# Will this change to a Trainium2 kernel pass its check?

The kernel runs 3 model parts in a row (nomic, lumina, bloom560) on the 8 cores of one Trainium2 chip. It is written with Tile and Bass and kept as a source tree under src/, which a build step joins into one file. The check builds it, runs it in the instruction-level simulator with the race detector on, and compares the outputs with a reference. The source before the change passes.

## The change

~~~diff
--- a/src/common/glu.py
+++ b/src/common/glu.py
@@ -62,9 +62,10 @@
             mark = core.dve.by(v.tensor_mul(out[:, cols], half, gate[32 * j:32 * j + rows, cols]))
     bank.give(mark)
     return mark
-def copy_out(core, on_act, out, ps, done):
+def copy_out(core, on_act, out, ps, *done):
     if on_act:
-        return core.on_act(out, ps, "Copy", (done,))
-    done.wait(core.nc.vector)
+        return core.on_act(out, ps, "Copy", done)
+    for m in done:
+        m.wait(core.nc.vector)
     return core.dve.by(core.nc.vector.tensor_copy(out, ps))
 
--- a/src/lumina/ffn.py
+++ b/src/lumina/ffn.py
@@ -73,6 +73,7 @@
     t, pe = core.t, core.nc.tensor
     ready.wait(pe)
     core.stream.need(pe, "l_d0", "l_d1")
+    core.stream.need(core.nc.vector, "l_m5")
     units = core.l_units.view
     mark = two_halves(core, core.side.next(), NEXT, [t["l_hidb"][:, m, :] for m in range(EARLY)],
                       lambda cols: [units["d", m // 2][:, m % 2, cols] for m in range(EARLY)], t["l_bparts"][0:NEXT, :], t["l_m5"])
--- a/src/lumina/fold.py
+++ b/src/lumina/fold.py
@@ -52,14 +52,4 @@
         last = core.dve.by(v.tensor_mul(t["l_bias"][:, 1, m:m + 1], t["l_bias"][:, 0, m:m + 1], gains[m]))
     core.banks.slot[6].give(last)
     last.wait(core.nc.scalar)
-def gate_row(core, n):
-    t, pe, q = core.t, core.nc.tensor, n % 3
-    j, out = ((2, t["l_m2"]), (5, t["l_m5"]))[n // 3]
-    bank = core.banks.slot[(4, 5)[n % 2]]
-    ps = bank.take(pe)
-    for i in range(4):
-        col = KD * j + 4 * q + i
-        lhsT = t["l_modb"][:, col:col + 1].to_broadcast([128, 128])
-        inst = core.nc.tensor.matmul(ps[:, 128 * i:128 * (i + 1)], lhsT=lhsT, rhs=core.c["ident"], start=True, stop=True)
-    bank.give(core.on_act(out[:, 512 * q:512 * (q + 1)], ps, "Copy", (core.pe.by(inst),)))
 
--- a/src/lumina/mod.py
+++ b/src/lumina/mod.py
@@ -1,4 +1,5 @@
-from src.common.mm import accumulate
+from src.common.banks import half_words
+from src.common.mm import accumulate, transposes
 from src.lumina.config import KD, MODS
 def condition(core):
     return core.on_act(core.t["l_scond"][:, :], core.params.col("l_cond", 0, KD), "Silu", (core.params.ready,))
@@ -24,4 +25,15 @@
     for i, j in enumerate((1, 4)):
         core.dve.by(v.tensor_scalar_add(t["l_plus"][:, i, :], flat[:, KD * j:KD * (j + 1)], 1.0))
     return core.dve.by(v.tensor_copy(t["l_modb"][:, :], flat))
+def rows(core, bank):
+    t, pe = core.t, core.nc.tensor
+    ps = half_words(bank.take(pe))[0:8 * MODS, 0:128]
+    core.mod_ready.wait(pe)
+    done = core.pe.by(transposes(core, [(ps, t["l_modb"][:, :])]))
+    mark = core.on_act(t["l_rows"][:, :], ps, "Copy", (done,))
+    bank.give(mark)
+    core.row_stored = core.stream.load("l_rows", core.dram["l_rows"][:, :], t["l_rows"][:, :], [mark])
+def gate(core, j, after):
+    row = core.dram["l_rows"][KD * j:KD * (j + 1), :].flatten().unsqueeze(0)
+    core.stream.load(f"l_m{j}", core.t[f"l_m{j}"][:, :], row.to_broadcast([128, 128 * KD]), [core.row_stored, *after])
 
--- a/src/lumina/out_proj.py
+++ b/src/lumina/out_proj.py
@@ -6,7 +6,7 @@
 OUT, TURNED = (0, 1, 4, 5), (6, 7, 2, 3)
 def gate(core, k):
     wo, v = core.t["l_wo"], core.nc.vector
-    core.stream.need(v, f"l_wo{k}")
+    core.stream.need(v, "l_m2", f"l_wo{k}")
     core.gated[k] = core.dve.by(v.tensor_mul(wo[:, k, :], wo[:, k, :], core.t["l_m2"][:, :]))
 def project(core, arrived):
     t, pe, v = core.t, core.nc.tensor, core.nc.vector
--- a/src/lumina/plan.py
+++ b/src/lumina/plan.py
@@ -64,6 +64,7 @@
     a.life = (L_ATT, L_OUT)
     a.take("l_mixA", [128, T], BF16)
     a.take("l_mixB", [64, T], BF16)
+    Region(core, F1 + 7680, WO, (N_FFN, N_FIN)).take("l_rows", [8 * MODS, 128], BF16)
     Region(core, F1 + 3072, WO, (L_QKV, L_OUT)).take("l_mixT", [128, KD, BLOCK], BF16)
     b = Region(core, F2, P, (L_OUT, L_FIN))
     b.take("l_x2", [128, D], F32)
--- a/src/nomic/flow.py
+++ b/src/nomic/flow.py
@@ -46,7 +46,7 @@
     prep.turn_x(core, core.banks.ring(5, 6, 7, 3))
     came = prep.share_x(core, exchange, [core.dve.mark(), core.act.mark()])
     n_qkv.gather_single(core)
-    ready = [prep.tables(core, side) for side in range(2)]
+    ready = prep.tables(core, 0)
     bulk(core, came)
     lengths = n_bound.Lengths(core, core.t["n_squares_at"], core.banks.slot[4])
     rope = Rope(core, core.t["n_rope_at"], UNIT, "halves", core.banks.ring(0, 1), core.banks.ring(2), lengths=lengths)
@@ -57,8 +57,9 @@
         m.wait(pe)
     core.warm(core.banks.slot[4], 5)
     rope.project(jobs[0])
-    prep.turn_tables(core, core.banks.ring(2, 3), 0, ready[0])
+    prep.turn_tables(core, core.banks.ring(2, 3), 0, ready)
     rope.project(jobs[1])
+    ready = prep.tables(core, 1)
     core.cast()
     core.mark_all(pe, v)
     att = n_att.bound(core)
@@ -70,7 +71,7 @@
             lengths.sums(1)
         rope.run(job, 1)
         if i == 0:
-            prep.turn_tables(core, core.banks.ring(6, 7), 1, ready[1])
+            prep.turn_tables(core, core.banks.ring(6, 7), 1, ready)
             core.act.mark().wait(v)
         if i == 1:
             n_bound.stretch(core)
@@ -122,13 +123,15 @@
     fold.begin()
     fold.weights(2)
     main_came = n_ffn.sibling(core, exchange, hid)
+    l_mod.rows(core, core.banks.slot[4])
+    l_mod.gate(core, 5, [])
     l_bound.stretch(core)
     l_bound.lengths(core)
     core.l_stretched.wait(v)
     core.l_spread = l_prep.spread(core)
     fold.weights(4)
     core.stream.quiet(main_came)
-    core.l_units.fetch([("d", 0), ("d", 1), ("g", 1), ("g", 2)], [fed])
+    core.l_units.fetch([("d", 0), ("d", 1)], [fed])
     core.pin_table()
     x1.wait(pe)
     y_main = n_fin.normalize(core, 0, MAIN, "main", *n_ffn.own(core, "main", main_came))
@@ -150,8 +153,6 @@
         if i == 2:
             l_fold.keep_biases(core)
             core.l_bounded = l_bound.decide(core, core.banks.slot[5])
-        for n in range(2 * i - 6, 2 * i - 4) if i > 2 else ():
-            l_fold.gate_row(core, n)
         if i == 4:
             y_rest = n_fin.normalize(core, 1, REST, "rest", *n_ffn.own_rest(core, rest_came))
     core.kt_ready = turned[-4:]
@@ -160,7 +161,8 @@
     core.l_padded = l_att.surround(core, exchange, [*core.now(), *lefts])
     y_came = n_fin.gather(core, exchange, [y_main, y_rest, *far])
     core.stream.hold(*far)
+    l_mod.gate(core, 2, [tables[-1][2]])
     l_in.out_projection(core, core.now())
-    core.l_units.load(5, [*core.kt_ready, y_rest, *lefts])
+    core.l_units.load(7, [*core.kt_ready, y_rest, *lefts])
     return own, near, far, y_came
 
--- a/src/nomic/prep.py
+++ b/src/nomic/prep.py
@@ -1,4 +1,5 @@
 from src.common.banks import half_words
+from src.common.glu import copy_out
 from src.common.mm import strided, transposes
 from src.nomic.config import BLOCK, D, KD, MAIN, REST
 def _places(side, tile):
@@ -11,12 +12,12 @@
         return core.dve.by(core.nc.vector.tensor_copy(out, in_))
     return core.on_act(out, in_, "Copy", (done,))
 def tables(core, side):
-    v, cs, x = core.nc.vector, core.t["n_cs"], core.t["n_x_nat"]
-    core.stream.need(v, f"tables{side}")
+    cs, x = core.t["n_cs"], core.t["n_x_nat"]
+    core.stream.need(core.nc.scalar if side else core.nc.vector, f"tables{side}")
     for n in range(2):
         out = x[:, 5 * side:5 * side + 5, D + 128 * n:D + 128 * (n + 1)].rearrange("p t (r c) -> p t r c", c=32)
-        core.dve.by(v.tensor_copy(out, cs[:, n, 5 * side:5 * side + 5, :].unsqueeze(2).to_broadcast([128, 5, 4, 32])))
-    return core.dve.mark()
+        mark = copy_out(core, side, out, cs[:, n, 5 * side:5 * side + 5, :].unsqueeze(2).to_broadcast([128, 5, 4, 32]))
+    return mark
 def turn_x(core, ring):
     t, pe = core.t, core.nc.tensor
     for tile in range(5):
--- a/src/schedule.py
+++ b/src/schedule.py
@@ -29,6 +29,7 @@
     core = Core(tc, ins)
     nc = tc.nc
     core.dram["n_y0"] = nc.dram_tensor("n_y0", [T, D], BF16)
+    core.dram["l_rows"] = nc.dram_tensor("l_rows", [72, 128], BF16)
     for s, (_, n) in enumerate(STORES):
         core.dram[f"l_y1{s}"] = nc.dram_tensor(f"l_y1{s}", [1024, n], BF16)
     region = Region(core, LOW, W, (N_PREP, END))
~~~

## Review

The diff replaces gate_row by a DRAM round trip through l_rows and later loads of l_m2 and l_m5. Starting from those names, this search asks where the tiles l_m2, l_m5, l_rows and l_modb are placed, who writes or reads them, and where mod_ready, gate_row and the stream's hold and quiet calls appear in src.

~~~text
$ grep -rnE 'l_m2|l_m5|l_rows|l_modb|mod_ready|gate_row|row_stored|l_scond|copy_out|l_mod\b|stream\.(hold|quiet)' src
src/bloom/flow.py:20:    core.stream.hold(came.left)
src/bloom/cache.py:2:from src.common.glu import copy_out
src/bloom/cache.py:21:    mark = copy_out(core, on_act, out, ps, done)
src/bloom/out.py:2:from src.common.glu import copy_out, two_halves
src/bloom/out.py:67:        core.stored.setdefault("b_out", []).append(copy_out(core, j, t["b_out"][:, cols], ps, done))
src/common/glu.py:65:def copy_out(core, on_act, out, ps, done):
src/nomic/flow.py:12:from src.lumina import mod as l_mod
src/nomic/flow.py:33:    core.stream.quiet(came)
src/nomic/flow.py:98:    core.stream.quiet(arrived[-1])
src/nomic/flow.py:104:    scond = l_mod.condition(core)
src/nomic/flow.py:114:        fold.came = l_mod.share(core, exchange, bank, columns, l_mod.matvec(core, columns, scond))
src/nomic/flow.py:115:        core.stream.quiet(came)
src/nomic/flow.py:130:    core.stream.quiet(main_came)
src/nomic/flow.py:154:            l_fold.gate_row(core, n)
src/nomic/flow.py:162:    core.stream.hold(*far)
src/nomic/ffn.py:1:from src.common.glu import copy_out, first_tiles, tile
src/nomic/ffn.py:42:        marks.append(copy_out(core, True, t["n_part_main"][:, HALF * j:HALF * (j + 1)], ps, done))
src/lumina/handover.py:2:from src.common.glu import copy_out
src/lumina/handover.py:19:        marks.append(copy_out(core, j == 0, t["l_xnT"][:, 0, ks, :], ps, done))
src/lumina/flow.py:61:    core.stream.quiet(*arrived)
src/lumina/flow.py:69:    core.stream.quiet(came, next_came)
src/lumina/flow.py:78:    core.stream.quiet(parts_came)
src/lumina/plan.py:22:    Region(core, P_TABLES, S, (N_FIN, L_ATT)).take("l_m2", [128, D], BF16)
src/lumina/plan.py:25:    low.take("l_m5", [128, D], BF16)
src/lumina/plan.py:49:    s.take("l_scond", [128, KD], BF16)
src/lumina/plan.py:53:    s.take("l_modb", [128, 8 * MODS], BF16)
src/lumina/mod.py:4:    return core.on_act(core.t["l_scond"][:, :], core.params.col("l_cond", 0, KD), "Silu", (core.params.ready,))
src/lumina/mod.py:10:        inst = accumulate(core, ps[:, m:m + 1], [(t["l_wmod"][:, k, 128 * m:128 * (m + 1)], t["l_scond"][:, k:k + 1]) for k in range(KD)])
src/lumina/mod.py:19:    return exchange.post("l_mod", moves, [mark])
src/lumina/mod.py:26:    return core.dve.by(v.tensor_copy(t["l_modb"][:, :], flat))
src/lumina/fold.py:13:        core.mod_ready = mod.vectors(core, self.came)
src/lumina/fold.py:25:        mark = core.on_act(tmp.view, raw[:, :, KX + k, :], "Copy", (core.mod_ready,), scale=plus[:, 0, KX + k:KX + k + 1])
src/lumina/fold.py:34:    raw, mod0 = t["l_wraw"], t["l_modb"]
src/lumina/fold.py:36:    core.mod_ready.wait(pe)
src/lumina/fold.py:55:def gate_row(core, n):
src/lumina/fold.py:57:    j, out = ((2, t["l_m2"]), (5, t["l_m5"]))[n // 3]
src/lumina/fold.py:62:        lhsT = t["l_modb"][:, col:col + 1].to_broadcast([128, 128])
src/lumina/finish.py:16:    gated = core.dve.by(v.tensor_mul(slot.view[:, 0:n], ps, t["l_m5"][:, cols]))
src/lumina/ffn.py:3:from src.common.glu import copy_out, first_tiles, tile, two_halves
src/lumina/ffn.py:78:                      lambda cols: [units["d", m // 2][:, m % 2, cols] for m in range(EARLY)], t["l_bparts"][0:NEXT, :], t["l_m5"])
(45 lines in all)
~~~

The search placed l_m2 at src/lumina/plan.py:22, l_m5 at line 25 and l_modb at line 53, with readers in src/lumina/finish.py:16 and src/lumina/ffn.py:78; the hold and quiet calls are in flow files. From the plan.py lines, this look asks which bytes and life spans those tiles have, and what else lies near F1 + 7680.

~~~text
$ cat -n src/lumina/plan.py | sed -n '1,80p'
1	from src.common.arena import Region
2	from src.common.core import BF16, F32
3	from src.common.layout import END, F1, F2, FFN_STATE, KEYS, P, P_FOLDED, P_MOD, P_TABLES, P_WORK, S, W, WO
4	from src.common.norms import Moments
5	from src.common.stages import L_ATT, L_FFN, L_FIN, L_OUT, L_QKV, N_ATT, N_FFN, N_FIN, N_OUT, N_PREP, N_QKV
6	from src.lumina import bound
7	from src.lumina.config import BLOCK, D, EARLY, FT, HEADS, KD, KX, MODS, NEXT, PAIR, T
8	def place(core, low):
9	    w = Region(core, W, W + 9 * 6144, None)
10	    for i, first in enumerate((N_FFN, N_FFN, N_FIN, N_FIN, N_FIN, N_FIN, N_FFN, L_QKV, L_QKV)):
11	        w.take(f"l_kept{i}" if i < 2 else f"l_unit{i - 2}", [128, 3072], BF16, (first, L_FFN))
12	    w = Region(core, FFN_STATE + 18432, F2, (L_FFN, L_FFN))
13	    for i in range(7, 10):
14	        w.take(f"l_unit{i}", [128, 3072], BF16)
15	    Region(core, WO, F2, (L_QKV, L_OUT)).take("l_wo", [128, KD, D], BF16)
16	    Region(core, P, P_FOLDED, (N_PREP, N_FFN)).take("l_wraw", [128, 3, KD, 64 * HEADS], BF16)
17	    Region(core, P_FOLDED, P_MOD, (N_FFN, L_QKV)).take("l_wf", [128, KX, 3 * 64 * HEADS], BF16)
18	    Region(core, P_MOD, P_TABLES, (N_PREP, N_OUT)).take("l_wmod", [128, KD, MODS * 128], BF16)
19	    low.take("l_cs", [128, 2, T // 128, 32], BF16)
20	    e = Region(core, P_TABLES, S, (N_PREP, N_ATT))
21	    e.take("l_nat", [128, T // 128, 256], BF16, (N_PREP, N_FFN))
22	    Region(core, P_TABLES, S, (N_FIN, L_ATT)).take("l_m2", [128, D], BF16)
23	    e.life = (N_QKV, L_QKV)
24	    e.take("l_tabT", [128, 2, T], BF16)
25	    low.take("l_m5", [128, D], BF16)
26	    Region(core, P_WORK, S, (N_FFN, N_FFN)).take("l_fold", [128, 2, 3, 64 * HEADS], F32)
27	    Region(core, P_WORK, S, (N_FIN, N_FIN)).take("l_xn", [128, D // 2], BF16)
28	    Region(core, P_MOD, P_WORK, (N_FIN, L_QKV)).take("l_xnT", [128, 8, KX, BLOCK], BF16)
29	    core.t["l_rope_at"] = Region(core, P_WORK, P_TABLES, (L_QKV, L_QKV))
30	    at = W + 9 * 6144, F1 + 6144, P_WORK, P_WORK + 3072, P_WORK + 9216
31	    *core.t["l_probs_at"], core.t["l_sums_at"] = [Region(core, a, a + 2048, (L_ATT, L_ATT)) for a in at]
32	    o = Region(core, P_WORK, P_WORK + 10400, (L_OUT, L_OUT))
33	    o.take("l_xn2", [128, D], BF16)
34	    o.at += 3072
35	    Region(core, o.at, S, (L_FIN, L_FIN)).take("l_gated_y", [128, 512], F32)
36	    o.take("l_h2T_own", [128, KD, BLOCK], BF16, (L_OUT, L_FFN))
37	    e = Region(core, P + 16384, P_WORK, (L_OUT, L_FIN))
38	    e.take("l_h2b", [128, KD, NEXT], BF16)
39	    e.take("l_x2b", [128, 8, NEXT], F32)
40	    e.take("l_bparts", [128, 1024], BF16)
41	    e.take("b_oparts", [128, 1024], BF16)
42	    e.take("l_x2b_own", [128, 8, NEXT], F32)
43	    e.take("l_h2b_own", [128, KD, NEXT], BF16)
44	    e.life = (L_FFN, L_FIN)
45	    e.take("l_hidb", [128, EARLY, NEXT], BF16)
46	    e.take("l_silu", [128, 2, PAIR + NEXT], BF16)
47	    core.t["spare"] = e
48	    s = Region(core, S, END, (N_PREP, L_FIN))
49	    s.take("l_scond", [128, KD], BF16)
50	    s.take("l_modc", [128, MODS], F32)
51	    s.take("l_modT", [128, 8, MODS], F32)
52	    s.take("l_plus", [128, 2, KD], F32)
53	    s.take("l_modb", [128, 8 * MODS], BF16)
54	    s.take("l_bias", [128, 2, 3], F32)
55	    s.take("l_vbias", [1, 64 * HEADS], BF16)
56	    s.take("l_ones", [1, 128], BF16)
57	    core.t["l_mo"] = [Moments(s, f"l_mo{i}", 4) for i in range(2)]
58	    core.t["small"] = s
59	    bound.place(core, s)
60	    a = Region(core, F2, P, (L_QKV, L_ATT))
61	    a.take("l_KT", [128, HEADS, T], BF16)
62	    a.take("l_QT", [128, HEADS, T], BF16)
63	    a.take("l_V", [128, T // 128, HEADS, 128], BF16)
64	    a.life = (L_ATT, L_OUT)
65	    a.take("l_mixA", [128, T], BF16)
66	    a.take("l_mixB", [64, T], BF16)
67	    Region(core, F1 + 3072, WO, (L_QKV, L_OUT)).take("l_mixT", [128, KD, BLOCK], BF16)
68	    b = Region(core, F2, P, (L_OUT, L_FIN))
69	    b.take("l_x2", [128, D], F32)
70	    b.life = (L_OUT, L_FFN)
71	    b.take("l_h2T", [128, KD, BLOCK], BF16)
72	    b.take("l_H", [128, KD, PAIR + NEXT], BF16)
73	    g = Region(core, FFN_STATE, FFN_STATE + 18432, (L_FFN, L_FIN))
74	    g.take("l_rs", [128, D], BF16)
75	    g.take("l_y", [128, D], BF16)
76	    g.take("l_hidT", [128, FT, PAIR], BF16)
77	    g.take("l_part", [128, D], BF16)
~~~

The lines place l_m2 at P_TABLES for N_FIN to L_ATT, l_m5 in low, and l_probs_at at F1 + 6144 in L_ATT. The src/nomic/flow.py hunks move tables, gate and unit loads; this look asks in which order streams, tables, x_nat and fold run around them.

~~~text
$ cat -n src/nomic/flow.py | sed -n '90,167p'
90	    core.padded.wait(pe)
91	    fork = Fork(core, core.t["n_bound"]["flag"][:, :], [decided])
92	    free = [*core.now(), came.left]
93	    n_in.matrix(core, "up", 0, free)
94	    small(core)
95	    l_in.modulation(core, (8,))
96	    att.guard(fork, [])
97	    arrived = n_att.send(core, exchange, att.run(n_att.UNITS, [valued], on_dve=range(4)))
98	    core.stream.quiet(arrived[-1])
99	    for name in ("gate", "up"):
100	        n_in.matrix(core, name, 1, free)
101	    tiles = n_out.begin(core, arrived)
102	    core.params.turn(core.banks.slot[4])
103	    core.params.ready.wait(act)
104	    scond = l_mod.condition(core)
105	    core.pin_table()
106	    tiles = n_out.project(core, tiles, arrived)
107	    marks = n_out.normalize(core, tiles)
108	    came = n_out.send(core, exchange, marks)
109	    core.l_units = l_ffn.Units(core)
110	    x1 = n_out.natural(core)
111	    fold = l_fold.Fold(core)
112	    def modulate(bank):
113	        columns = bank.view[:, UNIT:]
114	        fold.came = l_mod.share(core, exchange, bank, columns, l_mod.matvec(core, columns, scond))
115	        core.stream.quiet(came)
116	        for half in range(2):
117	            n_in.down(core, free, half)
118	        l_in.projections(core)
119	        b_cache.load_keys(core, core.now())
120	    hid = n_ffn.hidden(core, marks, came, modulate)
121	    fed = core.pe.mark()
122	    fold.begin()
123	    fold.weights(2)
124	    main_came = n_ffn.sibling(core, exchange, hid)
125	    l_bound.stretch(core)
126	    l_bound.lengths(core)
127	    core.l_stretched.wait(v)
128	    core.l_spread = l_prep.spread(core)
129	    fold.weights(4)
130	    core.stream.quiet(main_came)
131	    core.l_units.fetch([("d", 0), ("d", 1), ("g", 1), ("g", 2)], [fed])
132	    core.pin_table()
133	    x1.wait(pe)
134	    y_main = n_fin.normalize(core, 0, MAIN, "main", *n_ffn.own(core, "main", main_came))
135	    banks = core.banks.ring(6, 0)
136	    turned = [b_cache.turn(core, banks, two, True) for two in (4, 5)]
137	    xn = l_hand.normalize(core, y_main)
138	    rest_came = n_ffn.share_rests(core, exchange, n_ffn.rests(core))
139	    tables = l_prep.turn(core, core.banks.ring(1, 2))
140	    core.warm(core.banks.slot[4], 4)
141	    own = l_hand.turn(core, (core.banks.slot[4], core.banks.slot[5]), xn)
142	    near = l_hand.share_near(core, exchange, own)
143	    far = l_hand.share_far(core, exchange, near)
144	    l_prep.keep(core, tables)
145	    banks, biases = core.banks.ring(3, 0, 2, 1), l_fold.biases(core)
146	    for i, two in enumerate((6, 7, 3, 2, 1, 0)):
147	        turned.append(b_cache.turn(core, banks, two, i in (3, 5)))
148	        for _ in range(2) if i < 3 else ():
149	            next(biases, None)
150	        if i == 2:
151	            l_fold.keep_biases(core)
152	            core.l_bounded = l_bound.decide(core, core.banks.slot[5])
153	        for n in range(2 * i - 6, 2 * i - 4) if i > 2 else ():
154	            l_fold.gate_row(core, n)
155	        if i == 4:
156	            y_rest = n_fin.normalize(core, 1, REST, "rest", *n_ffn.own_rest(core, rest_came))
157	    core.kt_ready = turned[-4:]
158	    rest_came.left.wait(v)
159	    lefts = [main_came.left, rest_came.left, *(m.left for m in arrived)]
160	    core.l_padded = l_att.surround(core, exchange, [*core.now(), *lefts])
161	    y_came = n_fin.gather(core, exchange, [y_main, y_rest, *far])
162	    core.stream.hold(*far)
163	    l_in.out_projection(core, core.now())
164	    core.l_units.load(5, [*core.kt_ready, y_rest, *lefts])
165	    return own, near, far, y_came
~~~

The fold order shows l_units.fetch, tables, keep, the biases and y_rest between the new rows store and the new l_m2 load. The diff calls stream.load, need, hold and quiet; this look asks which queue and semaphore each load uses and what a need on the vector engine waits for.

~~~text
$ cat -n src/common/stream.py | sed -n '1,70p'
1	from src.common.sems import Count
2	class Stream:
3	    def __init__(self, tc, eng, name, ring, landed):
4	        self.tc, self.eng, self.issued, self.landed = tc, eng, 0, landed
5	        self.counts = [Count(tc, f"{name}{i}") for i in range(ring)]
6	    def load(self, name, out, in_, after=()):
7	        count = self.counts[self.issued % len(self.counts)]
8	        self.issued += 1
9	        count.wait(self.eng, count.n)
10	        for m in after:
11	            m.wait(self.eng)
12	        mark = count.by(self.eng.dma_start(out=out, in_=in_), 16)
13	        self.landed.setdefault(name, []).append(mark)
14	        return mark
15	    def group(self, name, pairs):
16	        count = Count(self.tc, name)
17	        self.landed[name] = [[count.by(self.eng.dma_start(out=out, in_=in_), 16) for out, in_ in pairs][-1]]
18	    def hold(self, *marks):
19	        for m in marks:
20	            m.wait(self.eng)
21	    def quiet(self, *posts):
22	        self.hold(*posts, *(p.left for p in posts))
23	    def need(self, eng, *names):
24	        for name in names:
25	            for m in self.landed[name]:
26	                m.wait(eng)
~~~

Lines 6 to 14 of stream.py make each load wait on its engine for the earlier load of its ring count, then for its marks. Open hazards: l_rows bytes reused before the store ends, l_m2 over tables still being read, l_unit slots refilled early, l_m5 read early. From the quiet calls in src/lumina/flow.py, this look asks who runs ahead of gating and ffn.

~~~text
$ cat -n src/lumina/flow.py | sed -n '22,100p'
22	        valued.append(l_qkv.value(core, vring, next(tiles)))
23	    def begin(chunk, first, *marks):
24	        for ms in (first, marks):
25	            for m in ms:
26	                m.wait(pe)
27	            value()
28	        rope.flush()
29	        for job in jobs[chunk]:
30	            rope.open(job)
31	    begin(0, own, near[0])
32	    near[1].wait(pe)
33	    for job in jobs[0][:2]:
34	        rope.run(job)
35	        value()
36	    rope.run(jobs[0][2])
37	    begin(1, [far[0]])
38	    far[1].wait(pe)
39	    for i, job in enumerate(jobs[1]):
40	        rope.run(job)
41	        if i < 2:
42	            value()
43	    keyed = core.dve.mark()
44	    while len(valued) < 8:
45	        value()
46	    turned = rope.flush()
47	    for m in far:
48	        m.wait(v)
49	    core.warm(core.banks.slot[7], 3)
50	    for m in (core.l_padded, keyed):
51	        m.wait(pe)
52	    b_cache.values(core, core.now())
53	    att.guard(fork, [turned])
54	    gates = [partial(l_out.gate, core, k) for ks in l_att.ORDER for k in ks]
55	    for f in gates[:3]:
56	        f()
57	    scaled = att.run(l_att.UNITS, valued, [[], [], [], gates[3:6], gates[6:8], gates[8:]], on_dve=range(3), late=(2, [turned]))
58	    arrived, attended = l_att.send(core, exchange, scaled), core.now()
59	    x2 = l_out.project(core, arrived)
60	    projected = core.pe.mark()
61	    core.stream.quiet(*arrived)
62	    b_cache.up(core, attended)
63	    b_cache.down(core, [projected, y_came.left])
64	    marks = l_out.normalize(core, x2)
65	    came, next_came = l_out.share(core, exchange, marks)
66	    l_out.keep(core, arrived, x2)
67	    joined = l_out.join(core, came, next_came)
68	    b_att.prepare(core)
69	    core.stream.quiet(came, next_came)
70	    core.l_units.load(3, [projected])
71	    b_att.loads(core)
72	    b_cache.projections(core, [*core.now(), y_came.left])
73	    l_ffn.start(core)
74	    l_ffn.first(core, core.l_units, marks, came, joined)
75	    x2_came = l_out.share_x2(core, exchange)
76	    l_ffn.hidden(core, core.l_units, range(2, EARLY))
77	    parts_came = l_ffn.early(core, exchange, core.dve.mark())
78	    core.stream.quiet(parts_came)
79	    core.l_units.load(2)
80	    steps = bloom.layer(core, exchange, parts_came, x2_came)
81	    between = lambda: next(steps, None)
82	    hid = l_ffn.hidden(core, core.l_units, range(6, FT), between)
83	    hid.wait(pe)
84	    states, pieces = [], len(l_ffn.PIECES)
85	    for q in range(pieces):
86	        while len(states) < min(pieces, max(q + 2, 3)):
87	            states.append(l_ffn.sibling(core, exchange, len(states), between))
88	        l_fin.piece(core, exchange, *l_ffn.own(core, states[q], between))
89	    for _ in steps:
90	        pass
91	    b_out.total(core, core.b_came)
~~~

Line 55 runs gates[:3] on the vector engine ahead of att.run, after att.guard(fork, [turned]); the gates may order row_stored before probs over F1 + 6144. Starting from l_probs_at in plan.py and units in the diff, this search asks which lines use those regions, the F1 offset, and the stream's engine and ring.

~~~text
$ grep -rnE 'probs_at|sums_at|\bF1\b|Stream\(|class Units|class Fork|class Region|def guard|P_TABLES|P_WORK|\bKD =|\bMODS|KD, MODS' src
src/bloom/config.py:2:KD = D // 128
src/bloom/plan.py:3:from src.common.layout import F1, F2, KEYS, P, P_WORK, S, WO
src/bloom/plan.py:7:    Region(core, KEYS, F1, (L_QKV, B_ATT)).take("b_KT", [128, B, PAST], BF16)
src/bloom/plan.py:9:    for i, at in enumerate((F2 + 15104, P_WORK + 4608)):
src/bloom/plan.py:11:    Region(core, P_WORK, P_WORK + 6144, (L_FFN, END)).take("b_wqkv", [128, 3, KD, 128], BF16)
src/bloom/plan.py:12:    a = Region(core, P_WORK + 9216, S, (L_FFN, END))
src/bloom/plan.py:17:    Region(core, F1, WO, (L_FFN, END)).take("b_wd", [128, FT, D], BF16)
src/common/arena.py:18:class Region:
src/common/core.py:17:        self.stream, self.front = Stream(tc, nc.sync, "stream", 12, landed), Stream(tc, nc.scalar, "front", 12, landed)
src/common/fork.py:3:class Fork:
src/common/layout.py:1:LOW, W, A, F1, WO, F2, P, S, END = 16512, 26624, 70400, 101248, 109568, 146432, 169728, 226304, 229368
src/common/layout.py:4:P_WORK = P_MOD + 12288
src/common/layout.py:5:P_TABLES = P_MOD + 27648
src/common/layout.py:7:KEYS = F1 - 16384
src/common/attention.py:25:    def guard(self, fork, ready):
src/nomic/config.py:2:KD = D // 128
src/nomic/plan.py:3:from src.common.layout import A, F1, F2, P, P_FOLDED, P_MOD, W, WO
src/nomic/plan.py:18:    a = Region(core, A, F1, (N_PREP, N_FIN))
src/nomic/plan.py:31:                                          (F1 + 6144, "n_rest_high", [REST, D // 2], F32, N_FIN)):
src/nomic/plan.py:33:    e = Region(core, F1, F2 + 1024, (N_PREP, N_QKV))
src/nomic/plan.py:46:    core.t["n_sums_at"] = Region(core, k.at, P, (N_QKV, N_ATT))
src/nomic/plan.py:47:    f = Region(core, F1, WO, (N_FIN, L_OUT))
src/nomic/attention.py:14:    att = Attention(core, "n_att", t["n_att_at"], [t["n_att_at"]] * 4, t["n_sums_at"], OWN, UNIT, T, (0, 2, 4), (6, 7))
src/lumina/config.py:9:MODS = 9
src/lumina/plan.py:3:from src.common.layout import END, F1, F2, FFN_STATE, KEYS, P, P_FOLDED, P_MOD, P_TABLES, P_WORK, S, W, WO
src/lumina/plan.py:7:from src.lumina.config import BLOCK, D, EARLY, FT, HEADS, KD, KX, MODS, NEXT, PAIR, T
src/lumina/plan.py:18:    Region(core, P_MOD, P_TABLES, (N_PREP, N_OUT)).take("l_wmod", [128, KD, MODS * 128], BF16)
src/lumina/plan.py:20:    e = Region(core, P_TABLES, S, (N_PREP, N_ATT))
src/lumina/plan.py:22:    Region(core, P_TABLES, S, (N_FIN, L_ATT)).take("l_m2", [128, D], BF16)
src/lumina/plan.py:26:    Region(core, P_WORK, S, (N_FFN, N_FFN)).take("l_fold", [128, 2, 3, 64 * HEADS], F32)
src/lumina/plan.py:27:    Region(core, P_WORK, S, (N_FIN, N_FIN)).take("l_xn", [128, D // 2], BF16)
src/lumina/plan.py:28:    Region(core, P_MOD, P_WORK, (N_FIN, L_QKV)).take("l_xnT", [128, 8, KX, BLOCK], BF16)
src/lumina/plan.py:29:    core.t["l_rope_at"] = Region(core, P_WORK, P_TABLES, (L_QKV, L_QKV))
src/lumina/plan.py:30:    at = W + 9 * 6144, F1 + 6144, P_WORK, P_WORK + 3072, P_WORK + 9216
src/lumina/plan.py:31:    *core.t["l_probs_at"], core.t["l_sums_at"] = [Region(core, a, a + 2048, (L_ATT, L_ATT)) for a in at]
src/lumina/plan.py:32:    o = Region(core, P_WORK, P_WORK + 10400, (L_OUT, L_OUT))
src/lumina/plan.py:37:    e = Region(core, P + 16384, P_WORK, (L_OUT, L_FIN))
src/lumina/plan.py:50:    s.take("l_modc", [128, MODS], F32)
src/lumina/plan.py:51:    s.take("l_modT", [128, 8, MODS], F32)
src/lumina/plan.py:53:    s.take("l_modb", [128, 8 * MODS], BF16)
(46 lines in all)
~~~

Layout gives F1 = 101248 and WO = 109568; the search shows nomic/plan.py:31 and line 47 over F1 in N_FIN, plus guard in src/common/attention.py; how the engines write l_probs was not shown. From that guard line, this look asks who writes and frees the probs regions, and which engines wait before the first write.

~~~text
$ cat -n src/common/attention.py | sed -n '22,101p'
22	        self.scaled, self.exps, self.products = [], {}, {}
23	    def bind(self, KT, QT, V, dest):
24	        self.KT, self.QT, self.V, self.dest = KT, QT, V, dest
25	    def guard(self, fork, ready):
26	        with fork.body():
27	            for m in ready:
28	                m.wait(self.core.nc.tensor)
29	            self._maxima()
30	    def _maxima(self):
31	        core, pe, v, act = self.core, self.core.nc.tensor, self.core.nc.vector, self.core.nc.scalar
32	        pes, dves, acts = (Count(core.tc, f"{self.name}_max_{eng}") for eng in ("pe", "dve", "act"))
33	        wide, rows = core.banks.wide(*self.firsts), Ring(Slot(core.banks.slot[b].view) for b in self.banks)
34	        for slot, b in zip(rows.slots, self.banks):
35	            slot.give(*core.banks.slot[b].owed)
36	        for h in range(3):
37	            for q in range(self.query_tiles):
38	                for p in range(self.parts):
39	                    slot = wide.next()
40	                    pair = slot.take(pe)
41	                    for b in range(2):
42	                        at = (2 * p + b) * self.width
43	                        inst = accumulate(core, pair[:, b, 0:self.width], [(self.QT[:, h, 128 * q:128 * (q + 1)], self.KT[:, h, at:at + self.width])])
44	                    pes.by(inst).wait(v)
45	                    slot.give(dves.by(v.tensor_reduce(self.part[:, h, q, p:p + 1], pair[:, :, 0:self.width], mybir.AxisListType.XY, mybir.AluOpType.max)))
46	            dves.mark().wait(v)
47	            dves.by(v.tensor_reduce(self.top[:, h, :], self.part[:, h, :, :], mybir.AxisListType.X, mybir.AluOpType.max)).wait(pe)
48	            for first in range(0, self.query_tiles, BANK // 128):
49	                last = min(first + BANK // 128, self.query_tiles)
50	                slot = rows.next()
51	                bank = slot.take(pe)
52	                for q in range(first, last):
53	                    at = 128 * (q - first)
54	                    inst = pe.matmul(bank[0:1, at:at + 128], lhsT=self.top[:, h, q:q + 1], rhs=core.c["ident"], start=True, stop=True)
55	                pes.by(inst).wait(act)
56	                out, in_ = self.QT[MAXROW, h, 128 * first:128 * last], bank[0:1, 0:128 * (last - first)]
57	                slot.give(acts.by(act.activation(out, in_, mybir.ActivationFunctionType.Copy)))
58	        acts.mark().wait(pe)
59	    def run(self, units, valued, beside=(), on_dve=(), late=((), ())):
60	        self.units, self.valued, self.on_dve, n = units, valued, on_dve, self.tiles // 2
61	        steps = [(u, s) for u in range(len(units)) for s in range(n)]
62	        self.wide = self.core.banks.wide(*self.firsts)
63	        for i in range(len(steps) + LAG + 2):
64	            if i < len(steps):
65	                for m in late[1] if steps[i] == (late[0], 0) else ():
66	                    m.wait(self.core.nc.tensor)
67	                self._scores(*steps[i])
68	            if LAG <= i < len(steps) + LAG:
69	                if i >= len(steps):
70	                    self._fill(2 * (i + 1 - len(steps)))
71	                self._product(*steps[i - LAG])
72	            u, s = divmod(i - LAG - 1, n)
73	            if s == n - 1 and u >= 0:
74	                self._normalize(u)
75	                for f in beside[u] if u < len(beside) else ():
76	                    f()
77	        self.core.banks.unwide(self.wide)
78	        return self.scaled
79	    def _fill(self, n):
80	        slot, zeros = self.wide.next(), self.core.t["zeros"]
81	        ps = slot.take(self.core.nc.tensor)[:, 0, :]
82	        for _ in range(n):
83	            inst = self.core.nc.tensor.matmul(ps, lhsT=zeros[:, 0:128], rhs=zeros[:, :], start=True, stop=True)
84	        slot.give(self.core.pe.by(inst))
85	    def _scores(self, u, s):
86	        core, (h, j) = self.core, self.units[u]
87	        slot = self.wide.next()
88	        pair = slot.take(core.nc.tensor)
89	        for b in range(2):
90	            kt = 2 * s + b
91	            inst = accumulate(core, pair[:, b, 0:self.unit], [(self.KT[:, h, 128 * kt:128 * (kt + 1)], self.QT[:, h, self.unit * j:self.unit * (j + 1)])])
92	        p, done = self.probs.next(), core.pe.by(inst)
93	        p.take(core.nc.scalar)
94	        mark = core.on_act(p.view[:, :, :], pair[:, :, 0:self.unit], "Exp", (done,), scale=SCALE)
95	        slot.give(mark)
96	        self.exps[u, s] = p, mark
97	    def _product(self, u, s):
98	        core, h = self.core, self.units[u][0]
99	        p, mark = self.exps.pop((u, s))
100	        bank = core.banks.slot[self.banks[u % 2]]
101	        ps = (bank.view if s else bank.take(core.nc.tensor))[:, 0:self.unit]
~~~

Lines 92 to 96 show the Exp on the scalar engine writing a probs slot after a tensor-engine mark and p.take, with no wait on row_stored there. From stream.py load and need, this search asks which loads an engine awaits between the rows store and that Exp, and which engine issues exchange posts.

~~~text
$ grep -rnE 'stream\.(load|need|group)\(|front\.(load|need|group)|nc\.(sync|gpsimd)|def (now|mark_all|post|body|rows|on_act|fetch|surround|keep_biases)\b' src
src/bloom/attention.py:18:    core.stream.load("b_alibi", t["b_alibi"][:, :], table[:, :].to_broadcast([128, PAST]), after)
src/bloom/attention.py:19:    core.stream.load("b_slope", t["b_slope"][:, :], core.ins["bloom560_slope"].unsqueeze(0).to_broadcast([128, 2]), after)
src/bloom/attention.py:22:    core.stream.need(v, "b_alibi", "b_slope")
src/bloom/attention.py:78:    core.stream.need(pe, "b_V")
src/bloom/cache.py:10:            core.stream.load("b_K", core.t[f"b_K{i}"][:, :, h, :], _keys(core.ins["bloom560_k_past"], 8 * i, 8, h), after)
src/bloom/cache.py:13:    core.stream.need(pe, "b_K")
src/bloom/cache.py:27:            core.stream.load("b_V", core.t["b_V"][:, first:first + 8, h, :], _keys(core.ins["bloom560_v_past"], first, 8, h), after)
src/bloom/cache.py:29:    core.stream.load("b_bias", core.t["b_bias"][:, :], core.ins["bloom560_b_down"].unsqueeze(0), after)
src/bloom/cache.py:30:    core.stream.load("b_wo", core.t["b_wo"][:, :], core.ins["bloom560_w_o"], after)
src/bloom/cache.py:32:        core.stream.load("b_wqkv", core.t["b_wqkv"][:, i, :, :], core.ins[f"bloom560_w_{name}"].rearrange("(p k) c -> p k c", k=KD), after)
src/bloom/cache.py:34:    core.stream.load("b_wu", core.t["b_wu"][:, :, :], core.ins["bloom560_w_up"].rearrange("(p k) c -> p k c", k=KD), after)
src/bloom/cache.py:36:    core.stream.load("b_wd", core.t["b_wd"][:, :, :], core.ins["bloom560_w_down"].rearrange("(k p) c -> p k c", p=128), after)
src/bloom/qkv.py:19:    core.stream.need(pe, "b_wqkv")
src/bloom/out.py:9:    core.stream.need(v, "params")
src/bloom/out.py:13:    core.stream.need(pe, "b_wo")
src/bloom/out.py:36:    core.stream.need(pe, "b_wu")
src/bloom/out.py:49:    core.stream.need(pe, "b_wd")
src/bloom/out.py:56:    core.stream.need(pe, "b_bias")
src/schedule.py:43:        core.pid, core.dve_pid = nc.sync.partition_id(), nc.vector.partition_id()
src/schedule.py:49:        nc.sync.dma_start(out=outs[0][:, :], in_=core.dram["n_y0"][:, :], max_dma_last_dim=D)
src/schedule.py:52:                nc.sync.dma_start(out=outs[2][:, :], in_=core.t["b_out"][:, :])
src/schedule.py:53:            nc.sync.dma_start(out=outs[1][:, first:first + n], in_=core.dram[f"l_y1{s}"][:, :])
src/common/params.py:25:        self.core.stream.group("params", [*self.pairs, *others])
src/common/params.py:28:        core.stream.need(pe, "params")
src/common/core.py:17:        self.stream, self.front = Stream(tc, nc.sync, "stream", 12, landed), Stream(tc, nc.scalar, "front", 12, landed)
src/common/core.py:28:    def now(self):
src/common/core.py:30:    def mark_all(self, *engs):
src/common/core.py:43:    def on_act(self, out, in_, func="Copy", after=(), **kw):
src/common/consts.py:25:    stream.load(name, tile[:, :], table[:, :])
src/common/consts.py:41:    core.stream.need(v, "ident_f32")
src/common/consts.py:49:    core.cast = lambda: (core.stream.need(v, "const", "const_f32"), core.stream.need(core.nc.tensor, "const_f32"), core.dve.by(v.tensor_copy(tile[:, :], staged[:, :])))
src/common/fork.py:13:    def body(self):
src/common/exchange.py:68:    def post(self, name, moves, after=(), only=None, left=None):
src/common/exchange.py:78:        pool = self.core.nc.gpsimd
src/nomic/flow.py:55:    core.stream.need(pe, "w_q", "w_k")
src/nomic/inputs.py:11:    core.stream.load(f"w_{n}", core.t["n_wqkv"][:, "qkv".index(n), :, :], core.ins[f"nomic_w_{n}"].rearrange("(p k) c -> p k c", k=KD))
src/nomic/inputs.py:41:    core.stream.load(f"n_w{name[0]}{half}", out[:, :, cols], view[:, :, cols], after)
src/nomic/inputs.py:45:    core.stream.load("n_wd", out[:, n * half:n * (half + 1), :], view[:, n * half:n * (half + 1), :], after)
src/nomic/attention.py:4:def surround(core):
src/nomic/attention.py:5:    t, v, pool = core.t, core.nc.vector, core.nc.gpsimd
(67 lines in all)
~~~

The listed lines show needs of b_K, b_V and others and a load of n_wd, and posts run on gpsimd; the lumina part of the list was cut, so intervening lumina needs remain unseen. The surround call in src/nomic/flow.py:160 yields l_padded, which the tensor engine awaits. This look asks how surround and the lumina Attention set-up order probs slots and what l_padded carries.

~~~text
$ cat -n src/lumina/attention.py | sed -n '1,60p'
1	from src.common.attention import Attention, constants
2	from src.lumina.config import BLOCK, T, UNIT
3	def surround(core, exchange, after):
4	    t = core.t
5	    for view, value in constants(t["l_KT"], t["l_QT"], t["l_V"]):
6	        after = [exchange.chore(lambda pool, view=view, value=value: pool.memset(view, value), after)]
7	    return after[0]
8	def bound(core):
9	    t = core.t
10	    att = Attention(core, "l_att", t["small"], t["l_probs_at"], t["l_sums_at"], T, UNIT, T, (6, 4, 0), (2, 3))
11	    def dest(h, cols):
12	        return t["l_mixA"][64 * h:64 * (h + 1), cols] if h < 2 else t["l_mixB"][:, cols]
13	    att.bind(t["l_KT"], t["l_QT"], t["l_V"], dest)
14	    return att
15	UNITS = [(h, j) for j in range(2) for h in range(2)] + [(2, 1), (2, 0)]
16	ORDER = (range(8, 12), range(4, 8), range(2, 4), range(2))
17	def send(core, exchange, scaled):
18	    t = core.t
19	    def single(slots):
20	        def moves(r):
21	            rows = slice(64 * (r % 2), 64 * (r % 2 + 1))
22	            return [(r ^ s, t["l_mixT"][rows, s // 2, :], t["l_mixB"][:, BLOCK * s:BLOCK * (s + 1)]) for s in slots]
23	        return moves
24	    def pair(slots):
25	        return lambda r: [(r ^ s, t["l_mixT"][:, s if s > 3 else 8 + s, :], t["l_mixA"][:, BLOCK * s:BLOCK * (s + 1)]) for s in slots]
26	    far, near = range(4, 8), range(4)
27	    moves = pair(near), pair(far), single(far), single(near)
28	    return [exchange.post(f"l_mix{i}", m, [scaled[last]]) for i, (m, last) in enumerate(zip(moves, (1, 3, 4, 5)))]
~~~

Those lines show l_padded as gpsimd memset chores after the given marks, and Attention built from l_probs_at, with no stream wait. The earlier list cut off the lumina entries, so this look asks which lumina lines load or await stream data between the rows store and the first Exp, and how units are fetched.

~~~text
$ grep -rnE 'stream\.|landed|def (fetch|load|take|need|start|first|early|keep|turn|spread|out_projection|projections|modulation|project|gate)\b|units\.|self\.(issued|order|loaded|slots|ring|at)\b|return \[?\(?.*mark' src/lumina
src/lumina/handover.py:11:def turn(core, banks, ready):
src/lumina/handover.py:21:    return marks
src/lumina/flow.py:61:    core.stream.quiet(*arrived)
src/lumina/flow.py:69:    core.stream.quiet(came, next_came)
src/lumina/flow.py:70:    core.l_units.load(3, [projected])
src/lumina/flow.py:78:    core.stream.quiet(parts_came)
src/lumina/flow.py:79:    core.l_units.load(2)
src/lumina/inputs.py:12:    core.stream.group("l_tables", [(core.t["l_cs"][16 * s:16 * (s + 1), n, :, :], core.ins[name][bass.ds(block * 128, 128), :].rearrange("(q j) c -> q j c", j=8))
src/lumina/inputs.py:14:def modulation(core, firsts):
src/lumina/inputs.py:17:        core.stream.load("l_wmod", core.t["l_wmod"][:, k:k + 4, :], view[:, k:k + 4, :])
src/lumina/inputs.py:18:def projections(core):
src/lumina/inputs.py:20:        core.stream.load("l_wraw", core.t["l_wraw"][:, i, :, :], core.ins[f"lumina_w_{n}"].rearrange("(k p) c -> p k c", p=128))
src/lumina/inputs.py:21:def out_projection(core, after):
src/lumina/inputs.py:22:    def load(rows, k, first):
src/lumina/inputs.py:23:        core.stream.load(f"l_wo{k}", core.t["l_wo"][rows, k, :], core.ins["lumina_w_o"][bass.ds(first, rows.stop - rows.start), :], after)
src/lumina/bound.py:14:    core.stream.need(v, "l_tables")
src/lumina/bound.py:19:    core.stream.need(v, "params")
src/lumina/mod.py:7:    core.stream.need(pe, "l_wmod")
src/lumina/mod.py:19:    return exchange.post("l_mod", moves, [mark])
src/lumina/fold.py:10:        self.ring = Ring(Slot(core.t["l_fold"][:, i, :, :]) for i in range(2))
src/lumina/fold.py:15:            core.stream.need(eng, "l_wraw")
src/lumina/fold.py:23:        tmp = self.ring.next()
src/lumina/fold.py:35:    core.stream.need(pe, "l_wraw")
src/lumina/ffn.py:15:        self.order = first + [(n, j) for j in range(3, FT // 2) for n in "gu"] + [("d", j) for j in range(2, FT // 2)]
src/lumina/ffn.py:16:        self.place = {unit: ring[i % 10] for i, unit in enumerate(self.order)} | {("d", i): Slot(t[f"l_kept{i}"]) for i in range(2)}
src/lumina/ffn.py:17:    def load(self, count, after=()):
src/lumina/ffn.py:18:        units = self.order[:count]
src/lumina/ffn.py:20:    def fetch(self, units, after=()):
src/lumina/ffn.py:31:            self.core.stream.load(f"l_{name}{j}", view, src, [*slot.owed, *after])
src/lumina/ffn.py:33:            if (name, j) in self.order:
src/lumina/ffn.py:34:                self.order.remove((name, j))
src/lumina/ffn.py:37:            self.core.stream.need(self.core.nc.tensor, f"l_{name}{m // 2}")
src/lumina/ffn.py:39:def start(core):
src/lumina/ffn.py:47:        units.slot[name, j].give(core.pe.mark())
src/lumina/ffn.py:49:        units.load(2)
src/lumina/ffn.py:54:    return units.lhsT("g", m), units.lhsT("u", m), dests
src/lumina/ffn.py:56:def first(core, units, ready, came, joined):
src/lumina/ffn.py:71:    return mark
src/lumina/ffn.py:72:def early(core, exchange, ready):
src/lumina/ffn.py:75:    core.stream.need(pe, "l_d0", "l_d1")
(56 lines in all)
~~~

The lumina list shows no scalar- or tensor-engine need in lumina/flow.py, qkv or rope for a load issued after l_rows; l_m2 is awaited on vector by the gates; part of the list was cut. This look asks whether att.guard's fork.body at src/common/fork.py:13 makes the scalar engine meet the sync engine.

~~~text
$ cat -n src/common/fork.py | sed -n '1,50p'
1	from contextlib import contextmanager
2	from src.common.sems import Count
3	class Fork:
4	    def __init__(self, core, flag, ready):
5	        self.nc = core.nc
6	        engines = [core.nc.tensor, core.nc.scalar, core.nc.vector]
7	        for eng in engines:
8	            for m in ready:
9	                m.wait(eng)
10	        self.value = core.nc.values_load(flag, engines=[eng.engine for eng in engines], min_val=0, max_val=1,
11	                                         skip_runtime_bounds_check_because="a comparison made it 0 or 1")
12	    @contextmanager
13	    def body(self):
14	        before = [(c, dict(c.passed)) for c in Count.every]
15	        with self.nc.If(self.value > 0):
16	            yield
17	        for c, passed in before:
18	            c.passed = passed
~~~

The fork names the tensor, scalar and vector engines and does not make scalar meet sync. Two things stay open: a later nomic load awaited by scalar or tensor, in nomic lines the earlier list cut off, and the tiles nomic/plan.py:18-47 places around F1 + 7680. This look asks for both.

~~~text
$ grep -rnE 'stream\.|Region\(|\bf\.take|n_rest_high|^D =|, D =|^D,|n_x_nat\"|n_cs\"|l_probs|dram\[' src/nomic
src/nomic/flow.py:33:    core.stream.quiet(came)
src/nomic/flow.py:55:    core.stream.need(pe, "w_q", "w_k")
src/nomic/flow.py:98:    core.stream.quiet(arrived[-1])
src/nomic/flow.py:115:        core.stream.quiet(came)
src/nomic/flow.py:130:    core.stream.quiet(main_came)
src/nomic/flow.py:162:    core.stream.hold(*far)
src/nomic/inputs.py:5:    t, load, h = core.t, core.stream.load, core.pid & 1
src/nomic/inputs.py:8:        load(f"x{i}", t["n_x_nat"][:, i:i + 2, 0:D], mains[:, i:i + 2, :])
src/nomic/inputs.py:9:    load("x4", t["n_x_nat"][:, 4, 0:D], _side(core.ins["nomic_x"][0:256, :], h, 1)[0])
src/nomic/inputs.py:11:    core.stream.load(f"w_{n}", core.t["n_wqkv"][:, "qkv".index(n), :, :], core.ins[f"nomic_w_{n}"].rearrange("(p k) c -> p k c", k=KD))
src/nomic/inputs.py:20:    t, load, pid = core.t, core.stream.load, core.pid
src/nomic/inputs.py:24:            load(f"tables{side}", t["n_cs"][:, n, 5 * side:5 * side + 4, :], _side(tab[256:, :], h, 128))
src/nomic/inputs.py:25:            load(f"tables{side}", t["n_cs"][:, n, 5 * side + 4, :], _side(tab[0:256, :], h, 1)[0])
src/nomic/inputs.py:27:    ins, t, load, block = core.ins, core.t, core.stream.load, (core.pid & 1) * 4 + ((core.pid >> 1) & 3)
src/nomic/inputs.py:41:    core.stream.load(f"n_w{name[0]}{half}", out[:, :, cols], view[:, :, cols], after)
src/nomic/inputs.py:45:    core.stream.load("n_wd", out[:, n * half:n * (half + 1), :], view[:, n * half:n * (half + 1), :], after)
src/nomic/bound.py:44:    flat = t["n_cs"][:, :, :, :].rearrange("p n t c -> p n (t c)")
src/nomic/plan.py:8:    w = Region(core, W, A, (N_PREP, N_FFN))
src/nomic/plan.py:12:    Region(core, P_FOLDED, P_MOD, (N_PREP, N_QKV)).take("n_wB", [128, KD, 128], BF16)
src/nomic/plan.py:13:    s = Region(core, w.at, A, (N_QKV, N_ATT))
src/nomic/plan.py:15:    u = Region(core, WO, F2, (N_ATT, N_FFN))
src/nomic/plan.py:18:    a = Region(core, A, F1, (N_PREP, N_FIN))
src/nomic/plan.py:31:                                          (F1 + 6144, "n_rest_high", [REST, D // 2], F32, N_FIN)):
src/nomic/plan.py:32:        Region(core, at, at + 1536, (first, N_FIN)).take(name, shape, dtype)
src/nomic/plan.py:33:    e = Region(core, F1, F2 + 1024, (N_PREP, N_QKV))
src/nomic/plan.py:36:    core.t["n_rope_at"] = Region(core, e.at, e.at + 4608, (N_QKV, N_QKV))
src/nomic/plan.py:37:    core.t["n_squares_at"] = [Region(core, e.at + at, e.at + at + 640, (N_QKV, N_QKV)) for at in (4608, 6144)]
src/nomic/plan.py:38:    e.take("n_x_nat", [128, 10, D + 256], BF16, (N_PREP, N_PREP))
src/nomic/plan.py:40:    e.take("n_cs", [128, 2, 10, 32], BF16, (N_PREP, N_PREP))
src/nomic/plan.py:41:    k = Region(core, F2 + 1024, P, (N_PREP, N_ATT))
src/nomic/plan.py:46:    core.t["n_sums_at"] = Region(core, k.at, P, (N_QKV, N_ATT))
src/nomic/plan.py:47:    f = Region(core, F1, WO, (N_FIN, L_OUT))
src/nomic/plan.py:48:    f.take("n_y_main", [128, D], BF16)
src/nomic/plan.py:49:    f.take("n_y_rest", [REST, D], BF16)
src/nomic/plan.py:51:    f.take("n_xhat_main", [128, D], BF16)
src/nomic/plan.py:52:    f.take("n_xhat_rest", [REST, D], BF16)
src/nomic/plan.py:53:    h = Region(core, F2, P, (N_FFN, N_FFN))
src/nomic/finish.py:22:    t, y0 = core.t, core.dram["n_y0"]
src/nomic/ffn.py:18:    core.stream.need(pe, "n_wg0", "n_wu0")
src/nomic/ffn.py:26:            core.stream.need(pe, "n_wg1", "n_wu1")
(52 lines in all)
~~~

The nomic lines closed placement near F1 + 7680 in N_FIN, since n_rest_high ends at F1 + 6144 + 1536, and showed n_x_nat's spans. The printed parts of the cut lists showed no scalar or tensor need for a load issued after l_rows and before the first Exp. This hand-in asks whether the race detector sees l_rows against l_probs.

## Verdict

1. The change turns gate_row into a DMA store of l_rows followed by DMA loads of l_m5 and l_m2.
2. l_rows starts at F1 + 7680 and holds 128 x 2 = 256 bytes in each partition, so it ends at F1 + 7936. src/lumina/plan.py:30-31 places a probs region at F1 + 6144 to F1 + 8192 in L_ATT. The declared stages differ, but a wait must still order the store's read before the Exp's write.
3. The store is awaited by the sync queue through row_stored (stream.py:10-11). Vector learns of it when the gates need l_m2.
4. lumina/flow.py:53-57 runs att.guard, then gates[:3] on vector, then att.run. The Exp on scalar (common/attention.py:92-94) waits for its tensor mark and p.take. turned and keyed are vector marks older than the gates; l_padded is a gpsimd chore. Fork names tensor, scalar and vector, and its waits precede the gates. No printed edge takes row_stored to scalar or tensor before the second probs slot is written.
5. n_rest_high ends at F1 + 7680, so it does not overlap. Units still total nine: two fetched, then load(7), where it was four and load(5).
6. Table side 1 starts at tile 5, byte 5 x 2048 = 10240, likely past the rope and squares regions.
7. Open: core.now, nomic/bound.py on n_cs, LOW's other users, the l_nat readers and list lines cut off. The heaviest risk is step 4, likely a data race.

Forecast: data race.

## The check

~~~text
tile_stack_nomic_lumina_bloom560.py: 54 modules, 2528 lines
E   concourse.bass_interp.WorkerRaceCondition: Worker process crashed during simulation: 1 (exit code 1), 2 (exit code 1), 3 (exit code 1), 4 (exit code 1), 5 (exit code 1), 6 (exit code 1), 7 (exit code 1), 8 (exit code 1)
E   Worker 1 raised bass_rust.RaceCondition: Single-core race (core 0)
E   WRITE(timed_kernel/l_att_p1_2449) without proper synchronization with prior op READ(timed_kernel/l_rows_199) that updates stream5 to 64, but this WRITE only waited on stream5 >= 48. The prior op is SDMA packets on HWDGE queue of SP (qSPDynamicHW) engines 0,1,2,3,4,5,6,7,8,9,10,11 (#76 on engine 0).
E   Prior Instruction I-1939 :  SP DMACopy wait:S[Activation_sequencer_88]>=1 out=[dt.bfloat16@l_rows_set:[[128, 72], [1, 128]]] in=[dt.bfloat16@timed_kernel/l_rows_199_set:[[128, 72], [1, 128]]] queue=qSPDynamicHW mode=Copy oob_is_err=True cce_op=AluOpType.bypass single_packet=False ant_dge_precooked=True  update:S[stream5]+=16 layer=timed_kernel
E   Current Instruction I-2950 : ACT Activation wait:S[pe]>=208 out=[dt.bfloat16@timed_kernel/l_att_p1_2449_set:[[1024, 128], [1, 1024]]] in=[dt.float32@psum_all_set+2048:[[4096, 128], [1, 1024]], 0, 0.125, 0] func=ActivationFunctionType.Exp  update:S[act]++1 layer=timed_kernel
E   Prior READ AP: PhysicalAccessPattern(ap=[[128, 72], [1, 128]], offset=0, dtype=dt.bfloat16, dynamic_ap_info=None, memref='timed_kernel/l_rows_199', memsetref='timed_kernel/l_rows_199_set', shape_register=None, bass_ap=None)
E   Current WRITE AP: PhysicalAccessPattern(ap=[[1024, 128], [1, 1024]], offset=0, dtype=dt.bfloat16, dynamic_ap_info=None, memref='timed_kernel/l_att_p1_2449', memsetref='timed_kernel/l_att_p1_2449_set', shape_register=None, bass_ap=None)
E   Shadow view of prior READ:1224
E   Shadow view of current WRITE:1944
E   Prior Instruction Traceback:
E     File "test_sim_stack_nomic_lumina_bloom560.py", line 1161, in test_tile_stack_nomic_lumina_bloom560
E       _rtest()
E     File "test_sim_stack_nomic_lumina_bloom560.py", line 867, in test_tile_stack_nomic_lumina_bloom560
E       _ret = tile_stack_nomic_lumina_bloom560_kernel(tc, ins, outs)
E     File "src/main.py:8, in tile_stack_nomic_lumina_bloom560_kernel
E       schedule__run(tc, ins, outs)
E     File "src/schedule.py:46, in schedule__run
E       lumina_flow__layer(core, exchange, *nomic_flow__layer(core, exchange))
E     File "src/nomic/flow.py:126, in nomic_flow__layer
E       lumina_mod__rows(core, core.banks.slot[4])
E     File "src/lumina/mod.py:35, in lumina_mod__rows
E       core.row_stored = core.stream.load("l_rows", core.dram["l_rows"][:, :], t["l_rows"][:, :], [mark])
E     File "src/common/stream.py:12, in load
E       mark = count.by(self.eng.dma_start(out=out, in_=in_), 16)
E   Current Instruction Traceback:
E     File "test_sim_stack_nomic_lumina_bloom560.py", line 1161, in test_tile_stack_nomic_lumina_bloom560
E       _rtest()
E     File "test_sim_stack_nomic_lumina_bloom560.py", line 867, in test_tile_stack_nomic_lumina_bloom560
E       _ret = tile_stack_nomic_lumina_bloom560_kernel(tc, ins, outs)
E     File "src/main.py:8, in tile_stack_nomic_lumina_bloom560_kernel
E       schedule__run(tc, ins, outs)
E     File "src/schedule.py:46, in schedule__run
E       lumina_flow__layer(core, exchange, *nomic_flow__layer(core, exchange))
E     File "src/lumina/flow.py:57, in lumina_flow__layer
E       scaled = att.run(lumina_attention__UNITS, valued, [[], [], [], gates[3:6], gates[6:8], gates[8:]], on_dve=range(3), late=(2, [turned]))
E     File "src/common/attention.py:67, in run
E       self._scores(*steps[i])
E     File "src/common/attention.py:94, in _scores
E       mark = core.on_act(p.view[:, :, :], pair[:, :, 0:self.unit], "Exp", (done,), scale=common_bound__SCALE)
E     File "src/common/core.py:46, in on_act
E       return self.act.by(self.nc.scalar.activation(out, in_, getattr(common_core__mybir.ActivationFunctionType, func), **kw))
E   caused by RuntimeError: in instruction I-2950: OpDebugInfo(OpDebugInfoData { op_name: None, tensorizer_id: None, filename: Some("tile_stack_nomic_lumina_bloom560.py"), lineno: Some(223), bass_funcname: Some("common_core__Core.on_act"), kernel_name: Some("test_tile_stack_nomic_lumina_bloom560:timed_kernel"), 
E   (The other workers' errors are in this exception's `raised`, and on stderr.)
1 failed
~~~

## Finding the cause

The check reported a data race: the Exp write of l_att_p1 had only waited on stream5 >= 48 while the l_rows store brings it to 64. A wait on row_stored ahead of the scores is the likely cure. From stream.py's Count import, this look asks how a mark waits and whether later increments of the same count can confuse a late wait.

~~~text
$ cat -n src/common/sems.py | sed -n '1,60p'
1	class Mark:
2	    def __init__(self, count, n):
3	        self.count, self.n = count, n
4	    def wait(self, eng):
5	        self.count.wait(eng, self.n)
6	class Count:
7	    every = []
8	    def __init__(self, tc, name):
9	        self.name, self.sem, self.n, self.passed = name, tc.alloc_semaphore(name), 0, {}
10	        Count.every.append(self)
11	    def by(self, inst, step=1):
12	        inst.then_inc(self.sem, step)
13	        self.n += step
14	        return Mark(self, self.n)
15	    def mark(self):
16	        return Mark(self, self.n)
17	    def wait(self, eng, n):
18	        key = str(eng.engine)
19	        if n > self.passed.get(key, 0):
20	            eng.wait_ge(self.sem, n)
21	            self.passed[key] = n
22	class Slot:
23	    def __init__(self, view):
24	        self.view, self.owed = view, []
25	    def take(self, *engs):
26	        for mark in self.owed:
27	            for eng in engs:
28	                mark.wait(eng)
29	        return self.view
30	    def give(self, *marks):
31	        self.owed = list(marks)
32	class Ring:
33	    def __init__(self, slots):
34	        self.slots, self.turn = list(slots), 0
35	    def next(self):
36	        slot = self.slots[self.turn % len(self.slots)]
37	        self.turn += 1
38	        return slot
~~~

Count.wait issues wait_ge only for a target above the highest one recorded for that engine, and marks on one count rise in order, so a late wait on row_stored is likely sound. Still open is the l_m2 load, which goes over bytes of l_nat and waits for tables[-1][2] besides row_stored and its ring count; this look asks which lines in src/lumina read l_nat and build that tuple.

~~~text
$ grep -rnE . src/lumina/prep.py
1:from src.common.banks import half_words
2:from src.common.mm import transposes
3:from src.lumina.config import T
4:def spread(core):
5:    v, t = core.nc.vector, core.t
6:    core.stream.need(v, "l_tables")
7:    for n in range(2):
8:        for r in range(2):
9:            out = t["l_nat"][:, :, 128 * n + 64 * r:128 * n + 64 * (r + 1)].rearrange("p b (c two) -> p b c two", two=2)
10:            mark = core.dve.by(v.tensor_copy(out, t["l_cs"][:, n, :, :].unsqueeze(3).to_broadcast([128, T // 128, 32, 2])))
11:    return mark
12:def turn(core, ring):
13:    t, pe, turned = core.t, core.nc.tensor, []
14:    core.l_spread.wait(pe)
15:    for n in range(2):
16:        bank = ring.next()
17:        ps = half_words(bank.take(pe))
18:        moves = [(ps[:, 128 * j:128 * (j + 1)], t["l_nat"][:, j, 128 * n:128 * (n + 1)]) for j in range(8)]
19:        turned.append((bank, ps, core.pe.by(transposes(core, moves))))
20:    return turned
21:def keep(core, turned):
22:    for n, (bank, ps, done) in enumerate(turned):
23:        out = core.t["l_tabT"][:, n, :].rearrange("p (c j) -> p c j", j=8)
24:        bank.give(core.on_act(out, ps.rearrange("p (j c) -> p c j", j=8), "Copy", (done,)))
~~~

In prep.py the last mark of turn, at line 19, follows both transposes of l_nat on the tensor engine, so tables[-1][2] covers the l_m2 overwrite. The n_cs tile is also flattened at src/nomic/bound.py:44; this look asks whether that stretch writes n_cs while the moved scalar copy could still read it.

~~~text
$ cat -n src/nomic/bound.py | sed -n '34,62p'
34	            sq.give(self.summed)
35	    def longest(self):
36	        core, v, columns = self.core, self.core.nc.vector, self.core.t["n_bound"]["columns"]
37	        self.summed.wait(v)
38	        for i, (kind, first) in enumerate((("q", 0), ("k", KEYS))):
39	            mark = core.dve.by(v.tensor_reduce(columns[:, i:i + 1], self.bank.view[:, first:self.at[kind]], mybir.AxisListType.X, mybir.AluOpType.max))
40	        self.bank.give(mark)
41	        return mark
42	def stretch(core):
43	    t = core.t
44	    flat = t["n_cs"][:, :, :, :].rearrange("p n t c -> p n (t c)")
45	    bound.stretch(core, t["n_bound"]["columns"][:, 2:3], t["n_stretch"][:, :, :], flat[:, 0, :], flat[:, 1, :])
46	def decide(core, bank, ready):
47	    t = core.t["n_bound"]
48	    bound.across(core, t, bank, 3, ready)
49	    tops = t["tops"]
50	    return bound.decide(core, t, tops[:, 2:3], tops[:, 0:1], tops[:, 1:2])
~~~

The stretch of nomic/bound.py reads n_cs through bound.stretch; the flow hunk's act.mark().wait(v) precedes it on vector. Remaining before the patch is whether another nomic tile shares F1 + 7680 around the store, since src/nomic/plan.py was seen only in single lines; this look asks what lies there.

~~~text
$ cat -n src/nomic/plan.py | sed -n '8,66p'
8	    w = Region(core, W, A, (N_PREP, N_FFN))
9	    w.take("n_wqkv", [128, 3, KD, 64 * HEADS], BF16, (N_PREP, N_QKV))
10	    w.take("n_wo", [128, KD, D], BF16, (N_PREP, N_OUT))
11	    w.take("n_wg", [128, KD, FT * 128], BF16)
12	    Region(core, P_FOLDED, P_MOD, (N_PREP, N_QKV)).take("n_wB", [128, KD, 128], BF16)
13	    s = Region(core, w.at, A, (N_QKV, N_ATT))
14	    core.t["n_att_at"] = s
15	    u = Region(core, WO, F2, (N_ATT, N_FFN))
16	    u.take("n_wu", [128, KD, FT * 128], BF16)
17	    u.take("n_wd", [128, FT, D], BF16)
18	    a = Region(core, A, F1, (N_PREP, N_FIN))
19	    a.take("n_rows", [128, 4, D], BF16)
20	    a.take("n_x_main", [128, D], BF16, (N_PREP, N_OUT))
21	    a.take("n_x_rest", [REST, D], BF16, (N_PREP, N_OUT))
22	    core.t["n_mo"] = [Moments(a, f"n_mo{i}", 2) for i in range(2)]
23	    a.take("n_mixT", [128, KD, BLOCK], BF16, (N_ATT, N_OUT))
24	    a.take("n_mixA", [128, OWN], BF16, (N_ATT, N_OUT))
25	    a.take("n_mixB", [64, OWN], BF16, (N_ATT, N_OUT))
26	    a.take("n_x1_main", [128, D], BF16, (N_OUT, N_FIN))
27	    a.take("n_x1T", [128, 2, KD, BLOCK], BF16, (N_OUT, N_FFN))
28	    a.take("n_rs_main", [128, D], BF16, (N_FFN, N_FIN))
29	    for at, name, shape, dtype, first in ((A + 6144, "n_rs_rest", [REST, D], BF16, N_FFN), (A + 7680, "n_mid_rest0", [REST, D // 2], F32, N_FIN),
30	                                          (A + 9472, "n_x1_rest", [REST, D], BF16, N_FFN), (A + 11008, "n_mid_rest1", [REST, D // 2], F32, N_FIN),
31	                                          (F1 + 6144, "n_rest_high", [REST, D // 2], F32, N_FIN)):
32	        Region(core, at, at + 1536, (first, N_FIN)).take(name, shape, dtype)
33	    e = Region(core, F1, F2 + 1024, (N_PREP, N_QKV))
34	    e.take("n_xT", [128, 2, KD, OWN], BF16)
35	    e.take("n_tabT", [128, 2, T], BF16)
36	    core.t["n_rope_at"] = Region(core, e.at, e.at + 4608, (N_QKV, N_QKV))
37	    core.t["n_squares_at"] = [Region(core, e.at + at, e.at + at + 640, (N_QKV, N_QKV)) for at in (4608, 6144)]
38	    e.take("n_x_nat", [128, 10, D + 256], BF16, (N_PREP, N_PREP))
39	    e.at += 1024 + 2560
40	    e.take("n_cs", [128, 2, 10, 32], BF16, (N_PREP, N_PREP))
41	    k = Region(core, F2 + 1024, P, (N_PREP, N_ATT))
42	    k.take("n_KT", [128, HEADS, T], BF16)
43	    k.take("n_QT", [128, HEADS, OWN], BF16)
44	    k.take("n_V", [128, T // 128, HEADS, 128], BF16)
45	    k.take("n_stretch", [128, 2, 320], BF16, (N_PREP, N_QKV))
46	    core.t["n_sums_at"] = Region(core, k.at, P, (N_QKV, N_ATT))
47	    f = Region(core, F1, WO, (N_FIN, L_OUT))
48	    f.take("n_y_main", [128, D], BF16)
49	    f.take("n_y_rest", [REST, D], BF16)
50	    f.life = (N_OUT, N_OUT)
51	    f.take("n_xhat_main", [128, D], BF16)
52	    f.take("n_xhat_rest", [REST, D], BF16)
53	    h = Region(core, F2, P, (N_FFN, N_FFN))
54	    h.take("n_silu", [128, 2, UNIT], BF16)
55	    h.take("n_hidT", [128, FT, UNIT], BF16, (N_FFN, N_FIN))
56	    h.take("n_part_main", [128, D], BF16, (N_FFN, N_FIN))
57	    h.take("n_part_rest", [2 * REST, D], BF16, (N_FFN, N_FIN))
58	    h.life = (N_FIN, N_FIN)
59	    h.take("n_mid_main", [128, D], F32)
~~~

The printed plan shows n_rest_high ending at F1 + 7680 and no other tile in those lines over l_rows in N_FFN or N_FIN, so placement in those stages is sound; n_xT belongs to N_PREP to N_QKV. This patch asks whether making the tensor engine await row_stored before the scores cures the reported race.

The message names the Exp write of l_att_p1 (common/attention.py:94) against the SP queue's read of l_rows (lumina/mod.py:35). The store raises stream5 to 64, while the Exp is ordered only after 48. src/lumina/plan.py:30-31 puts a probs region at F1 + 6144 to F1 + 8192; the change puts l_rows, 256 bytes on each of its 72 partitions, at F1 + 7680, inside it. The stages N_FIN and L_ATT differ, but they place memory and add no wait here. The sync queue waits for row_stored, and vector learns of it through l_m2 in gates[:3]. The Exp waits on scalar for a tensor mark, and up to the reported Exp no printed wait of either engine takes a vector mark from after those gates. The line of the change that set it off is the l_rows placement in plan.py, without a reuse wait.

~~~diff
--- a/src/lumina/flow.py
+++ b/src/lumina/flow.py
@@ -47,7 +47,7 @@
     for m in far:
         m.wait(v)
     core.warm(core.banks.slot[7], 3)
-    for m in (core.l_padded, keyed):
+    for m in (core.l_padded, keyed, core.row_stored):
         m.wait(pe)
     b_cache.values(core, core.now())
     att.guard(fork, [turned])
~~~

The tensor engine waits for stream5 at 64 before the scores, and each Exp waits for a later tensor mark, so the reported race should vanish. The check likely passes; no other shared bytes were found unordered, though the readers of low and core.now were not read.

~~~text
tile_stack_nomic_lumina_bloom560.py: 54 modules, 2528 lines
Relative error of output 0 in the simulator: 4.432e-03
Relative error of output 1 in the simulator: 5.051e-03
Relative error of output 2 in the simulator: 6.664e-03
1 passed
~~~

## Why

The change stores l_rows to DRAM on the SP queue (src/lumina/mod.py), and that DMA raises stream5 to 64. l_rows lies at F1 + 7680, inside the probs region from F1 + 6144 to F1 + 8192 that src/lumina/plan.py gives to L_ATT. The Exp in src/common/attention.py writes l_att_p1 after a tensor-engine mark, and the race detector reported that this write had only waited on stream5 >= 48. The gates at src/lumina/flow.py:55-56 await l_m2 on vector, which did not order the reported scalar write. Adding core.row_stored to the tensor engine's waits before att.guard and att.run was the one edit, and that run passed.

In these runs, separate life spans in plan.py did not order a DMA's read before a later write to the same bytes, while a wait on that DMA's mark, inherited by the writer through the tensor engine, did.

Read before the verdict: src/lumina/plan.py:1-80, src/nomic/flow.py:90-167, src/common/stream.py:1-70, src/lumina/flow.py:22-100, src/common/attention.py:22-101, src/lumina/attention.py:1-60, src/common/fork.py:1-50.
